# Will this change to a Trainium2 kernel pass its check?

The kernel runs 3 model parts in a row (tinystar, lstm, stablelm) on the 8 cores of one Trainium2 chip. It is written with Tile and Bass and kept as a source tree under src/, which a build step joins into one file. The check builds it, runs it in the instruction-level simulator with the race detector on, and compares the outputs with a reference. The source before the change passes.

## The change

~~~diff
--- a/src/lstm/config.py
+++ b/src/lstm/config.py
@@ -5,5 +5,6 @@
 SKIP = 256
 SOURCE_K = 6
 I, F, G, O = range(4)
-BANKS = ((G, I, F), (O,))
+BANKS = ((G, I), (F,), (O,))
+PAIR = 2
 
--- a/src/lstm/load.py
+++ b/src/lstm/load.py
@@ -10,7 +10,7 @@
     view = k.ins["lstm_w_o"].rearrange("(k p) (c n) -> p k c n", p=P, c=CORES)
     s.load(a.tile("l_w_o")[:], view[:, :, mine, :].rearrange("p k c n -> p k (c n)"))
     view = k.ins["lstm_b_in"].rearrange("(g c n) -> g c n", g=GATES, c=CORES)
-    s.load(a.tile("l_b_in")[:], view[:, mine, :].rearrange("g c n -> c g n"))
+    s.load(a.tile("l_b_in")[:], view[:, mine, :].rearrange("g c n -> g (c n)"))
     s.load(a.tile("l_b_o")[:], k.ins["lstm_b_o"].rearrange("(c n) -> c n", c=CORES)[mine, :])
     s.load(a.tile("l_h0")[:], k.ins["lstm_h0"])
     s.load(a.tile("l_c0")[:], k.ins["lstm_c0"].rearrange("s (c n) -> s c n", c=CORES)[:, mine, :].rearrange("s c n -> s (c n)"))
--- a/src/lstm/plan.py
+++ b/src/lstm/plan.py
@@ -9,7 +9,8 @@
         Span("l_w_in", [P, K, GATES, P], BF16, LOAD, LAST),
         Span("l_w_back", [P, K, GATES, P], BF16, LOAD, LAST),
         Span("l_w_o", [P, K, P], BF16, LOAD, LAST),
-        Span("l_b_in", [1, GATES, P], BF16, LOAD, LAST),
+        Span("l_b_in", [GATES, P], BF16, LOAD, HAND),
+        Span("l_bias", [P, GATES], F32, HAND, LAST),
         Span("l_b_o", [1, P], BF16, LOAD, LAST),
         Span("l_h0", [SEQS, WIDTH], BF16, LOAD, HAND),
         Span("l_c0", [SEQS, P], BF16, LOAD, HAND),
@@ -18,7 +19,7 @@
         Span("l_x_own", [P, ROWS], BF16, HAND, LAST),
         Span("l_y1", [SEQS, STEPS, P], BF16, HAND, LAST),
     ]
-    used = ["l0", "sx"] + [f"l{min(s, STEPS - 1)}" for s in range(2, STEPS + 1)]
+    used = ["l0", "l2"] + [f"l{min(s, STEPS - 1)}" for s in range(2, STEPS + 1)]
     out += [Span(f"l_state{s}", [P, K, SEQS], BF16, HAND, used[s]) for s in range(STEPS + 1)]
     out += [Span(f"l_mine{s}", [P, SEQS], BF16, HAND, LAST) for s in range(2)]
     out += [Span(f"l_cell{s}", [P, SEQS], F32, HAND, LAST) for s in range(2)]
--- a/src/lstm/project.py
+++ b/src/lstm/project.py
@@ -9,7 +9,7 @@
     for i in range(K):
         nc.tensor.matmul(out, lhsT=state[:, i, first : first + count], rhs=a.tile("l_w_o")[:, i, :], start=False, stop=i == K - 1)
 def step_rows(k, s, state):
-    ps = k.arena.bank(2, [SEQS, P])
+    ps = k.arena.bank(3, [SEQS, P])
     rows(k, s, state, ps)
     k.nc.vector.tensor_copy(k.arena.tile("l_y1")[:, s, :], ps[:])
 def buffer(k):
--- a/src/lstm/start.py
+++ b/src/lstm/start.py
@@ -1,6 +1,6 @@
 import concourse.bass as bass
 from src.common.kit import ALU, BF16, CORES
-from src.lstm.config import K, P, SEQS, SKIP, SOURCE_K
+from src.lstm.config import G, GATES, K, P, SEQS, SKIP, SOURCE_K
 from src.tinystar.config import BLOCK, RUN
 def inputs(k, y0T):
     k.exchange.gather("x1", y0T[:, 1].rearrange("p k j -> p (k j)"), "R p f -> S p R f")
@@ -22,8 +22,12 @@
         k.nc.sync.dma_start(out=own[:, 1 + i], in_=a.tile("l_xT2")[:, :, i, mine, :].rearrange("p c k j -> p c (k j)"))
 def state(k):
     a, nc = k.arena, k.nc
-    ps = a.bank(7, [P, K + 1, SEQS], BF16)
+    ps = a.bank(7, [P, K + 2, SEQS], BF16)
     ident = k.consts.ident[:SEQS, :SEQS]
+    nc.tensor.transpose(ps[:, K + 1, 0:GATES], a.tile("l_b_in")[:], k.consts.ident[:GATES, :GATES])
+    bias = a.tile("l_bias")
+    for g in range(GATES):
+        nc.vector.tensor_scalar(out=bias[:, g : g + 1], in0=ps[:, K + 1, g : g + 1], scalar1=1.0 if g == G else 0.5, scalar2=None, op0=ALU.mult)
     for i in range(K):
         nc.tensor.transpose(ps[:, i, :], a.tile("l_h0")[:, i * P : (i + 1) * P], ident)
     nc.tensor.transpose(ps[:, K, :], a.tile("l_c0")[:], ident)
--- a/src/lstm/step.py
+++ b/src/lstm/step.py
@@ -1,37 +1,42 @@
 from src.common.kit import ACT, ALU
-from src.lstm.config import BANKS, F, G, I, K, O, P, SEQS, SOURCE_K
+from src.lstm.config import BANKS, F, G, I, K, O, P, PAIR, SEQS, SOURCE_K
 from src.lstm.start import rows
-def input_part(k, s):
-    nc, a = k.nc, k.arena
-    out = []
+def input_parts(k, s):
+    nc, a, out = k.nc, k.arena, []
     for b, gates in enumerate(BANKS):
-        ps = a.bank(2 * (s % 2) + b, [P, len(gates), SEQS])
+        ps = a.bank(b, [P, len(gates), PAIR * SEQS])
         out.append(ps)
         for n, g in enumerate(gates):
-            nc.tensor.matmul(ps[:, n, :], lhsT=a.tile("l_b_in")[:, g, :], rhs=k.consts.ones[:, :SEQS], start=n == 0, stop=False)
             for i in range(K):
                 at = 0
-                for piece, count in rows(k, i % SOURCE_K, s * SEQS, SEQS):
-                    nc.tensor.matmul(ps[:, n, at : at + count], lhsT=a.tile("l_w_in")[:, i, g, :], rhs=piece, start=False, stop=False)
+                for piece, count in rows(k, i % SOURCE_K, s * SEQS, PAIR * SEQS):
+                    start = n == i == at == 0
+                    nc.tensor.matmul(ps[:, n, at : at + count], lhsT=a.tile("l_w_in")[:, i, g, :], rhs=piece, start=start, stop=False, skip_group_check=True)
                     at += count
     return out
-def state_part(k, banks, state):
+def of_step(ps, s):
+    at = s % PAIR * SEQS
+    return ps[:, :, at : at + SEQS]
+def state_part(k, s, banks, state):
     nc, w = k.nc, k.arena.tile("l_w_back")
     for ps, gates in zip(banks, BANKS):
         for n, g in enumerate(gates):
             for i in range(K):
-                nc.tensor.matmul(ps[:, n, :], lhsT=w[:, i, g, :], rhs=state[:, i, :], start=False, stop=i == K - 1 and g == gates[-1])
+                nc.tensor.matmul(of_step(ps, s)[:, n, :], lhsT=w[:, i, g, :], rhs=state[:, i, :], start=False, stop=False, skip_group_check=True)
 def cell(k, s, banks, twice):
     nc, a = k.nc, k.arena
-    gate = {g: ps[:, n, :] for ps, gates in zip(banks, BANKS) for n, g in enumerate(gates)}
+    gate = {g: of_step(ps, s)[:, n, :] for ps, gates in zip(banks, BANKS) for n, g in enumerate(gates)}
     act, new, mine = a.fresh(f"l_act{s % 2}"), a.fresh(f"l_cell{(s + 1) % 2}"), a.fresh(f"l_mine{s % 2}")
-    g, i, f, o, x, y, t, so = (act[:, n, :] for n in range(8))
-    nc.scalar.activation(out=g, in_=gate[G], func=ACT.Tanh)
-    nc.scalar.activation(out=act[:, 1:3, :], in_=banks[0][:, 1:3, :], func=ACT.Tanh, scale=0.5)
+    x, y, t, so = (act[:, n, :] for n in range(4, 8))
+    def tanh(g):
+        out = act[:, g, :]
+        nc.scalar.activation(out=out, in_=gate[g], func=ACT.Tanh, scale=1.0 if g == G else 0.5, bias=a.tile("l_bias")[:, g : g + 1])
+        return out
+    g, i = tanh(G), tanh(I)
     nc.vector.scalar_tensor_tensor(out=y, in0=i, scalar=1.0, in1=g, op0=ALU.add, op1=ALU.mult)
-    nc.vector.scalar_tensor_tensor(out=x, in0=f, scalar=1.0, in1=twice[:], op0=ALU.add, op1=ALU.mult)
+    nc.vector.scalar_tensor_tensor(out=x, in0=tanh(F), scalar=1.0, in1=twice[:], op0=ALU.add, op1=ALU.mult)
     nc.vector.scalar_tensor_tensor(out=new[:], in0=x, scalar=0.5, in1=y, op0=ALU.mult, op1=ALU.add)
-    nc.scalar.activation(out=o, in_=gate[O], func=ACT.Tanh, scale=0.5)
+    o = tanh(O)
     nc.scalar.activation(out=t, in_=new[:], func=ACT.Tanh, scale=0.5)
     nc.vector.tensor_scalar(out=so, in0=o, scalar1=0.5, scalar2=0.5, op0=ALU.mult, op1=ALU.add)
     nc.vector.tensor_tensor(out=mine[:], in0=so, in1=t, op=ALU.mult)
--- a/src/schedule.py
+++ b/src/schedule.py
@@ -1,15 +1,16 @@
 from src.common import consts, stream
 from src.common.arena import Arena
 from src.common.exchange import Exchange
+from src.common.order import by_hand
 from src.common.stream import Stream
 from src.lstm import load as l_load, plan as l_plan, project as l_project, start as l_start, step as l_step
-from src.lstm.config import STEPS
+from src.lstm.config import PAIR, STEPS
 from src.stablelm import inputs as s_inputs, load as s_load, plan as s_plan, project as s_project, qkv as s_qkv, rope, score, soft, value
-from src.stablelm.config import CHUNKS, EARLY
+from src.stablelm.config import CHUNKS, EARLY, FIRST_VALUES
 from src.tinystar import attend, ffn, finish, load as t_load, plan as t_plan, project as t_project, qkv as t_qkv
 from src.tinystar.config import LAYERS
 STAGES = ["setup"] + [f"t{i}.{s}" for i in range(LAYERS) for s in ("norm", "qkv", "attend", "proj", "ffn")]
-STAGES += ["hand", "l0", "l1", "sx"] + [f"l{s}" for s in range(2, STEPS)] + ["sqkv", "sscore", "ssoft", "svalue", "sproj", "end"]
+STAGES += ["hand"] + [f"l{s}" for s in range(STEPS)] + ["sscore", "ssoft", "svalue", "sproj", "end"]
 def all_spans():
     return consts.spans("setup", "end") + stream.spans("setup", "t1.ffn") + t_plan.spans() + l_plan.spans() + s_plan.spans()
 def flat(tile, lead):
@@ -17,73 +18,106 @@
     return tile[:].rearrange(f"p r {names} -> p r ({names})") if len(tile.shape) > 3 else tile[:]
 def tinystar(k):
     t_load.tokens(k)
-    t_load.weights(k, 0, "qkvo")
+    t_load.weights(k, 0, "kv")
+    t_load.weights(k, 0, "q")
     t_load.vectors(k)
     t_load.mask(k)
     t_load.blanks(k)
-    keys = iter(range(CHUNKS))
     with k.exchange.session({f"kv{i}": k.arena.tile(f"t_kv_all{i}")[:] for i in range(LAYERS)}):
         for layer in range(LAYERS):
             hT = t_qkv.normed(k, layer, "g_a", "b_a", 7)
             every = t_qkv.keys_values(k, layer, hT)
             k.stream.hold(every)
-            t_load.weights(k, layer, "up")
+            for part in ("o", "up"):
+                t_load.weights(k, layer, part)
             qz = t_qkv.queries(k, layer, hT)
-            t_keys, values = t_qkv.spread(k, every)
+            keys, values = t_qkv.spread(k, every)
             if layer == 0:
-                for c in range(EARLY[0]):
-                    s_load.keys(k, next(keys))
+                raw = [s_load.keys(k, c) for c in range(EARLY)]
             else:
                 l_load.weights(k)
-            mixT = attend.attend(k, qz, t_keys, values)
+            mixT = attend.attend(k, qz, keys, values)
             t_load.weights(k, layer, "down")
+            if layer == 0:
+                for part in ("kv", "q"):
+                    t_load.weights(k, 1, part)
+            else:
+                s_load.weights(k)
             t_project.attention_out(k, layer, mixT)
             hT = t_qkv.normed(k, layer, "g_m", "b_m", 5)
+            ffn.ffn(k, layer, hT)
             if layer == 0:
-                t_load.weights(k, 1, "qkvo")
-            else:
-                for c in range(EARLY[1]):
-                    s_load.keys(k, next(keys))
-            ffn.ffn(k, layer, hT)
+                for c in range(EARLY):
+                    s_load.turn(k, c, raw[c])
     return finish.rounded(k)
 def lstm(k, y0T):
     slots = {n: flat(k.arena.tile(f"l_xT{n[1]}"), 2) for n in ("x1", "x2")}
     slots |= {f"state{s}": k.arena.tile(f"l_state{s}")[:] for s in range(1, STEPS + 1)}
     slots |= {"x3": k.arena.tile("s_x")[:]}
-    with k.exchange.session(slots):
+    with k.exchange.session(slots), by_hand(k, "PE", "DVE", "ACT", "POOL"):
         l_start.inputs(k, y0T)
         twice = l_start.state(k)
+        l_start.own_block(k)
         k.stream.hold(slots["x2"])
-        l_start.own_block(k)
-        states = [k.arena.tile("l_state0")[:]]
+        states, between = [k.arena.tile("l_state0")[:]], Between(k)
         for s in range(STEPS):
-            banks = l_step.input_part(k, s)
-            l_step.state_part(k, banks, states[s])
+            if s % PAIR == 0:
+                banks = l_step.input_parts(k, s)
+            l_step.state_part(k, s, banks, states[s])
             mine, twice = l_step.cell(k, s, banks, twice)
             states.append(l_step.spread(k, s, mine))
-            between(k, s, states[s + 1])
-            l_project.step_rows(k, s, states[s + 1])
-            if s == 1:
-                s_inputs.gather(k, states)
-def between(k, s, arrived):
-    k.stream.hold(arrived)
-    if s == 0:
-        s_load.weights(k)
-    if 1 <= s <= CHUNKS - sum(EARLY):
-        s_load.keys(k, sum(EARLY) + s - 1)
-    if s > CHUNKS - sum(EARLY):
-        s_load.values(k, s - CHUNKS + sum(EARLY) - 1)
-def stablelm(k):
-    qkv = s_qkv.qkv(k, s_qkv.normed(k))
-    rope.turn(k, qkv)
-    score.new_key(k, qkv)
-    qd = score.columns(k, qkv)
-    for c in range(STEPS - 1 - CHUNKS + sum(EARLY), CHUNKS):
+            if s > 0:
+                l_project.step_rows(k, s - 1, states[s])
+            between.step(s, states)
+        l_project.step_rows(k, STEPS - 1, states[STEPS])
+    return between
+class Between:
+    def __init__(self, k):
+        self.k, self.raw = k, {}
+    def load(self, chunk):
+        if EARLY <= chunk < CHUNKS:
+            self.raw[chunk] = s_load.keys(self.k, chunk)
+        elif CHUNKS <= chunk < CHUNKS + FIRST_VALUES:
+            s_load.values(self.k, chunk - CHUNKS)
+    def turn(self, chunk):
+        if EARLY <= chunk < CHUNKS:
+            s_load.turn(self.k, chunk, self.raw.pop(chunk))
+    def step(self, s, states):
+        k = self.k
+        if s > 0:
+            k.stream.hold(states[s])
+        self.load(EARLY + s)
+        if s == 2:
+            s_inputs.gather(k, states)
+        if s == 3:
+            self.hT = s_qkv.normed(k)
+        if s == 4:
+            self.ps = s_qkv.start(k)
+        if 4 <= s < 6:
+            s_qkv.products(k, self.ps, self.hT, range(8 * (s - 4), 8 * (s - 3)))
+        if s == 5:
+            self.qkv = s_qkv.rows(k, self.ps)
+            rope.turn(k, self.qkv)
+            score.new_key(k, self.qkv)
+        if s == 6:
+            self.qd, self.ps = score.columns(k, self.qkv), score.start(k)
+        if s >= 6:
+            for c in range(2 * (s - 6), 2 * (s - 5)):
+                score.past(k, self.ps, self.qd, c)
+        self.turn(EARLY + s)
+def stablelm(k, begun):
+    for c in range(4, CHUNKS):
+        score.past(k, begun.ps, begun.qd, c)
+    sT = score.stored(k, begun.ps)
+    for c in range(FIRST_VALUES, CHUNKS):
         s_load.values(k, c)
-    p = soft.softmax(k, score.past(k, qd))
+    p = soft.softmax(k, sT)
     s_load.out_weight(k)
-    new_ps = value.new_part(k, qkv)
-    mixT = value.mix(k, value.past(k, value.columns(k, p)), new_ps)
+    new_ps = value.new_part(k, begun.qkv)
+    pd, ps = value.columns(k, p), value.start(k)
+    for c in range(CHUNKS):
+        value.past(k, ps, pd, c)
+    mixT = value.mix(k, ps, new_ps)
     s_project.output(k, mixT)
 def run(tc, ctx, kit):
     k = kit
@@ -93,10 +127,10 @@
     y0, y0T = tinystar(k)
     s_load.vectors(k)
     score.clear(k)
-    lstm(k, y0T)
+    begun = lstm(k, y0T)
     last = {"y0": finish.buffer(k), "y1": l_project.buffer(k), "y2": k.arena.tile("s_y2_all")[:], "mixT": flat(k.arena.tile("s_mixT_all"), 2)}
     with k.exchange.session(last):
         finish.output(k, y0)
         l_project.output(k)
-        stablelm(k)
+        stablelm(k, begun)
 
--- a/src/stablelm/config.py
+++ b/src/stablelm/config.py
@@ -12,5 +12,6 @@
 CHUNK = 16
 CHUNKS = SEQS // CHUNK
 TURN = 4
-EARLY = (2, 3)
+EARLY = 1
+FIRST_VALUES = 1
 
--- a/src/stablelm/load.py
+++ b/src/stablelm/load.py
@@ -19,9 +19,11 @@
     view = k.ins[f"stablelm_{name}_past"].rearrange("b h (s l) e -> (h s) b (l e)", l=LO)
     return view[:, chunk * CHUNK : (chunk + 1) * CHUNK, :]
 def keys(k, chunk):
-    a = k.arena
-    raw, out = a.fresh(f"s_raw{chunk % 2}"), a.tile(f"s_k{chunk}")
+    raw = k.arena.fresh(f"s_raw{chunk % 2}")
     k.stream.load(raw[:], cache(k, "k", chunk))
+    return raw
+def turn(k, chunk, raw):
+    out = k.arena.tile(f"s_k{chunk}")
     for b in range(0, CHUNK, TURN):
         flat = lambda t: t[:, b : b + TURN, :].rearrange("p b f -> p (b f)").bitcast(U32)
         k.nc.vector.transpose(out=flat(out), in_=flat(raw))
--- a/src/stablelm/plan.py
+++ b/src/stablelm/plan.py
@@ -1,28 +1,28 @@
 from src.common import norm, params
 from src.common.arena import Span
 from src.common.kit import BF16, CORES, F32
-from src.stablelm.config import CHUNK, CHUNKS, EARLY, HALF, HEAD, HI, K, LO, OWN, OWN_WIDTH, P, PAST, ROT, SEQS, WIDTH
+from src.stablelm.config import CHUNK, CHUNKS, EARLY, FIRST_VALUES, HALF, HEAD, HI, K, LO, OWN, OWN_WIDTH, P, PAST, ROT, SEQS, WIDTH
 PARAM_ROWS = 2 * K
 def spans():
-    a, z = "sx", "end"
-    out = norm.spans("s", HALF, a, "sqkv") + params.spans("s", PARAM_ROWS, "hand", "hand", "sqkv")
+    z = "end"
+    out = norm.spans("s", HALF, "l3", "l3") + params.spans("s", PARAM_ROWS, "hand", "hand", "l3")
     out += [
-        Span("s_w_qkv", [P, K, 3 * OWN_WIDTH], BF16, "hand", "sqkv"),
-        Span("s_w_o", [P, K, OWN_WIDTH], BF16, "svalue", z),
-        Span("s_b_qkv", [1, 3 * OWN_WIDTH], BF16, "hand", "sqkv"),
-        Span("s_turn", [P, 2 * ROT], BF16, "hand", "sqkv"),
-        Span("s_x_mine", [P, P], BF16, a, a),
+        Span("s_w_qkv", [P, K, 3 * OWN_WIDTH], BF16, "t1.ffn", "l5"),
+        Span("s_w_o", [P, K, OWN_WIDTH], BF16, "ssoft", z),
+        Span("s_b_qkv", [1, 3 * OWN_WIDTH], BF16, "hand", "l4"),
+        Span("s_turn", [P, 2 * ROT], BF16, "hand", "l5"),
+        Span("s_x_mine", [P, P], BF16, "l2", "l2"),
         Span("s_x", [P, CORES, P], BF16, "hand", z),
-        Span("s_x_own", [P, OWN_WIDTH], BF16, a, z),
-        Span("s_hT", [P, K, P], BF16, "sqkv", "sqkv"),
-        Span("s_qkv", [P, 3 * OWN_WIDTH], F32, "sqkv", "svalue"),
-        Span("s_rot", [P, 4, 2 * OWN, ROT], F32, "sqkv", "sqkv"),
-        Span("s_q", [P, OWN_WIDTH], BF16, "sqkv", "sqkv"),
-        Span("s_prod", [P, OWN_WIDTH], F32, "sqkv", "sqkv"),
+        Span("s_x_own", [P, OWN_WIDTH], BF16, "l2", z),
+        Span("s_hT", [P, K, P], BF16, "l3", "l5"),
+        Span("s_qkv", [P, 3 * OWN_WIDTH], F32, "l5", "svalue"),
+        Span("s_rot", [P, 4, 2 * OWN, ROT], F32, "l5", "l5"),
+        Span("s_q", [P, OWN_WIDTH], BF16, "l6", "l6"),
+        Span("s_prod", [P, OWN_WIDTH], F32, "l5", "l5"),
         Span("s_qd", [P, SEQS, 2, OWN], BF16, "hand", "sscore"),
-        Span("s_new", [P, 8, OWN], F32, "sqkv", "svalue"),
+        Span("s_new", [P, 8, OWN], F32, "l5", "svalue"),
         Span("s_sT", [P, SEQS * OWN], F32, "sscore", "ssoft"),
-        Span("s_p", [P, LO, OWN, HI], BF16, "ssoft", "ssoft"),
+        Span("s_p", [P, LO, OWN, HI], BF16, "ssoft", "svalue"),
         Span("s_e", [P, OWN, LO, HI], F32, "ssoft", "ssoft"),
         Span("s_pd", [P, SEQS, LO, OWN], BF16, "hand", "svalue"),
         Span("s_pv", [P, OWN_WIDTH], BF16, "svalue", "svalue"),
@@ -33,9 +33,9 @@
         Span("s_y2", [P, OWN_WIDTH], BF16, "sproj", z),
         Span("s_y2_all", [P, CORES, OWN_WIDTH], BF16, "l7", z),
     ]
-    first = ["t0.attend"] * EARLY[0] + ["t1.ffn"] * EARLY[1] + ["hand"] * (CHUNKS - sum(EARLY))
-    out += [Span(f"s_k{i}", [P, CHUNK, LO * HEAD], BF16, first[i], "sscore") for i in range(CHUNKS)]
-    out += [Span(f"s_raw{i}", [P, CHUNK, LO * HEAD], BF16, "t0.attend", "l3") for i in range(2)]
-    out += [Span(f"s_v{i}", [P, CHUNK, LO * HEAD], BF16, f"l{4 + i}" if i < 4 else "sscore", "svalue") for i in range(CHUNKS)]
+    come = lambda chunk: "t0.attend" if chunk < EARLY else f"l{chunk - EARLY}"
+    out += [Span(f"s_k{i}", [P, CHUNK, LO * HEAD], BF16, "t0.ffn" if i < EARLY else come(i), "sscore") for i in range(CHUNKS)]
+    out += [Span(f"s_raw{i}", [P, CHUNK, LO * HEAD], BF16, "t0.attend", "l6") for i in range(2)]
+    out += [Span(f"s_v{i}", [P, CHUNK, LO * HEAD], BF16, come(CHUNKS + i) if i < FIRST_VALUES else "sscore", "svalue") for i in range(CHUNKS)]
     return out
 
--- a/src/stablelm/qkv.py
+++ b/src/stablelm/qkv.py
@@ -10,16 +10,19 @@
     hT, p = a.tile("s_hT"), k.params["s"]
     norm.gain_bias(k, hT, ps, p.col("g_a"), p.col("b_a"), K, lambda i: i % KHALF)
     return hT
-def qkv(k, hT):
-    nc, a = k.nc, k.arena
-    w, bias, ps = a.tile("s_w_qkv"), a.tile("s_b_qkv"), a.bank(4, [P, 3 * OWN_WIDTH])
+def start(k):
+    ps, bias = k.arena.bank(4, [P, 3 * OWN_WIDTH]), k.arena.tile("s_b_qkv")
     for lo, hi in CUTS:
-        nc.tensor.matmul(ps[:, lo:hi], lhsT=k.consts.ones[:], rhs=bias[:, lo:hi], start=True, stop=False)
-    for i in range(K):
+        k.nc.tensor.matmul(ps[:, lo:hi], lhsT=k.consts.ones[:], rhs=bias[:, lo:hi], start=True, stop=False)
+    return ps
+def products(k, ps, hT, blocks):
+    w = k.arena.tile("s_w_qkv")
+    for i in blocks:
         for lo, hi in CUTS:
-            nc.tensor.matmul(ps[:, lo:hi], lhsT=hT[:, i, :], rhs=w[:, i, lo:hi], start=False, stop=i == K - 1)
-    out = a.tile("s_qkv")
+            k.nc.tensor.matmul(ps[:, lo:hi], lhsT=hT[:, i, :], rhs=w[:, i, lo:hi], start=False, stop=i == K - 1)
+def rows(k, ps):
+    out = k.arena.tile("s_qkv")
     for lo, hi in CUTS:
-        nc.vector.tensor_copy(out[:, lo:hi], ps[:, lo:hi])
+        k.nc.vector.tensor_copy(out[:, lo:hi], ps[:, lo:hi])
     return out
 
--- a/src/stablelm/score.py
+++ b/src/stablelm/score.py
@@ -20,15 +20,16 @@
         rows = slice(PAIR * h, PAIR * (h + 1))
         nc.vector.tensor_copy(qd[rows, :, :, h], ps[rows].rearrange("p two b -> p b two"))
     return qd
-def past(k, qd):
-    nc, a = k.nc, k.arena
-    ps, sT = a.bank(7, [P, SEQS, OWN]), a.tile("s_sT")
-    for c in range(CHUNKS):
-        keys = a.tile(f"s_k{c}")[:].rearrange("p b (l two) -> p b two l", two=2)
-        for b in range(CHUNK):
-            s = c * CHUNK + b
-            for par in range(2):
-                nc.tensor.matmul(ps[:, s, :], lhsT=keys[:, b, par, :], rhs=qd[:, s, par, :], start=par == 0, stop=par == 1)
-    nc.vector.tensor_copy(sT[:].rearrange("p (b h) -> p b h", h=OWN), ps[:])
+def start(k):
+    return k.arena.bank(7, [P, SEQS, OWN])
+def past(k, ps, qd, chunk):
+    keys = k.arena.tile(f"s_k{chunk}")[:].rearrange("p b (l two) -> p b two l", two=2)
+    for b in range(CHUNK):
+        s = chunk * CHUNK + b
+        for par in range(2):
+            k.nc.tensor.matmul(ps[:, s, :], lhsT=keys[:, b, par, :], rhs=qd[:, s, par, :], start=par == 0, stop=par == 1)
+def stored(k, ps):
+    sT = k.arena.tile("s_sT")
+    k.nc.vector.tensor_copy(sT[:].rearrange("p (b h) -> p b h", h=OWN), ps[:])
     return sT
 
--- a/src/stablelm/value.py
+++ b/src/stablelm/value.py
@@ -20,17 +20,15 @@
     for n in range(2):
         nc.tensor.transpose(ps[:, n, :], pv[:, n * P : (n + 1) * P], k.consts.ident[:])
     return ps
-def past(k, pd):
-    nc, a = k.nc, k.arena
-    ps = a.bank(4, [P, SEQS, 2, OWN])
-    for c in range(CHUNKS):
-        v = a.tile(f"s_v{c}")
-        for b in range(CHUNK):
-            s = c * CHUNK + b
-            for pair in range(LO // 2):
-                cols = slice(2 * pair, 2 * pair + 2)
-                nc.tensor.matmul(ps[:, s], lhsT=v[:, b, pair * P : (pair + 1) * P], rhs=pd[:, s, cols, :], start=pair == 0, stop=pair == 1)
-    return ps
+def start(k):
+    return k.arena.bank(4, [P, SEQS, 2, OWN])
+def past(k, ps, pd, chunk):
+    v = k.arena.tile(f"s_v{chunk}")
+    for b in range(CHUNK):
+        s = chunk * CHUNK + b
+        for pair in range(LO // 2):
+            cols = slice(2 * pair, 2 * pair + 2)
+            k.nc.tensor.matmul(ps[:, s], lhsT=v[:, b, pair * P : (pair + 1) * P], rhs=pd[:, s, cols, :], start=pair == 0, stop=pair == 1)
 def mix(k, past_ps, new_ps):
     nc, a = k.nc, k.arena
     odd, half, mine = a.tile("s_odd"), a.tile("s_mix_half"), a.tile("s_mixT")
--- a/src/tinystar/load.py
+++ b/src/tinystar/load.py
@@ -36,11 +36,11 @@
     w = lambda name: k.ins[f"tinystar_w_{name}"][layer]
     by_k = lambda ap: ap.rearrange("(k p) n -> p k n", p=P)
     s = k.stream
-    if part == "qkvo":
+    if part == "kv":
         s.ring(f"kv{layer}", [P, KW, P], [(slice(0, HEAD), by_k(w("k"))), (slice(HEAD, P), by_k(w("v")))])
-        for name in ("q", "o"):
-            for half in range(2):
-                s.ring(f"{name}{layer}{half}", [P, KW // 2, WIDTH], by_k(w(name))[:, half * KW // 2 : (half + 1) * KW // 2, :])
+    if part in ("q", "o"):
+        for half in range(2):
+            s.ring(f"{part}{layer}{half}", [P, KW // 2, WIDTH], by_k(w(part))[:, half * KW // 2 : (half + 1) * KW // 2, :])
     if part == "up":
         for i in range(HIDDEN // UP_COLS):
             s.ring(f"up{layer}{i}", [P, KW, UP_COLS], by_k(w("up"))[:, :, i * UP_COLS : (i + 1) * UP_COLS])
~~~

## Review

The diff moves l_project.step_rows from bank(2) to bank(3), gives the LSTM gates banks 0 to 2 for two steps, uses banks 4 to 7 inside the LSTM, and wraps the LSTM in by_hand. Which lines of src/ name a bank, and where are bank, fresh, tile and by_hand defined?

~~~text
$ grep -rnE 'bank\(|def (bank|fresh|tile|by_hand|gather|hold|load|ring|session)|by_hand' src
src/main.py:10:def tile_stack_tinystar_lstm_stablelm_kernel(tc, ins, outs):
src/tinystar/mix.py:9:    bank = a.bank(6 + pair % 2, [P, 512])
src/tinystar/project.py:19:    ps = k.arena.bank(0, [P, WIDTH])
src/tinystar/finish.py:8:    ps = a.bank(5, [P, WIDTH], BF16)
src/tinystar/ffn.py:9:    rows = a.bank(6, [P, WIDTH])
src/tinystar/ffn.py:13:        ps = a.bank(c % 4, [P, per, P])
src/tinystar/attend.py:2:from src.common.order import by_hand
src/tinystar/attend.py:8:        ps = k.arena.bank(3 * (pair % 2) + b, [128, cols])
src/tinystar/attend.py:25:    with by_hand(k, "PE", "DVE", "ACT", "POOL"):
src/tinystar/qkv.py:7:    ps = a.bank(bank, [P, WIDTH], BF16)
src/tinystar/qkv.py:16:    ps = a.bank(2, [P, P])
src/tinystar/qkv.py:25:    ps = a.bank(0, [P, KW, P])
src/tinystar/qkv.py:44:    ps = a.bank(3, [P, BLOCKS, CHUNKS, HEAD], BF16)
src/common/params.py:21:        ps = a.bank(bank, [P, total], BF16)
src/common/arena.py:50:    def tile(self, name):
src/common/arena.py:55:    def fresh(self, name, shape=None, dtype=None):
src/common/arena.py:62:    def bank(self, number, shape, dtype=mybir.dt.float32):
src/common/stream.py:11:    def hold(self, arrived):
src/common/stream.py:13:    def load(self, out, src):
src/common/stream.py:18:    def ring(self, name, shape, src):
src/common/order.py:3:def by_hand(k, *names):
src/common/exchange.py:8:    def session(self, slots):
src/common/exchange.py:13:    def gather(self, name, mine, pattern="R p f -> S p R f"):
src/lstm/step.py:8:        ps = a.bank(2 * (s % 2) + b, [P, len(gates), SEQS])
src/lstm/start.py:25:    ps = a.bank(7, [P, K + 1, SEQS], BF16)
src/lstm/project.py:12:    ps = k.arena.bank(2, [SEQS, P])
src/build.py:158:def load(name):
src/stablelm/soft.py:6:    ps, new, e, p = a.bank(4, [P, OWN, PAST]), a.tile("s_new"), a.tile("s_e"), a.tile("s_p")
src/stablelm/score.py:15:    ps = a.bank(6, [P, 2, SEQS], BF16)
src/stablelm/score.py:25:    ps, sT = a.bank(7, [P, SEQS, OWN]), a.tile("s_sT")
src/stablelm/inputs.py:6:def gather(k, states):
src/stablelm/inputs.py:8:    ps = a.bank(3, [P, P])
src/stablelm/project.py:5:    ps, w = a.bank(4, [P, OWN_WIDTH]), a.tile("s_w_o")
src/stablelm/value.py:6:    ps, pd = a.bank(7, [P, LO, SEQS], BF16), a.tile("s_pd")
src/stablelm/value.py:19:    ps = a.bank(6, [P, 2, SEQS], BF16)
src/stablelm/value.py:25:    ps = a.bank(4, [P, SEQS, 2, OWN])
src/stablelm/qkv.py:8:    ps = a.bank(6, [P, HALF], BF16)
src/stablelm/qkv.py:15:    w, bias, ps = a.tile("s_w_qkv"), a.tile("s_b_qkv"), a.bank(4, [P, 3 * OWN_WIDTH])
~~~

The grep listed the banks: s_inputs.gather also takes bank 3 (src/stablelm/inputs.py line 8), and the definitions of bank, fresh and tile lie in src/common/arena.py from line 50. Open hazards: shared banks, span overlaps, by_hand engine order, stream holds. How does the arena place spans, and what happens when a bank or a tile is taken again?

~~~text
$ cat -n src/common/arena.py | sed -n '1,75p'
1	import random
2	import concourse.bass as bass
3	from concourse import mybir
4	SBUF_LIMIT = 190 * 1024
5	BANK_BYTES = 2048
6	ALIGN = 64
7	WIDTH = {mybir.dt.float32: 4, mybir.dt.int32: 4, mybir.dt.uint32: 4, mybir.dt.bfloat16: 2}
8	def per_partition(shape, dtype):
9	    n = WIDTH[dtype]
10	    for d in shape[1:]:
11	        n *= d
12	    return n
13	class Span:
14	    def __init__(self, name, shape, dtype, first, last, at=None):
15	        self.name, self.shape, self.dtype = name, list(shape), dtype
16	        self.first, self.last, self.at = first, last, at
17	        self.bytes = -(-per_partition(shape, dtype) // ALIGN) * ALIGN
18	def lay(order, live):
19	    done, found = [], {}
20	    for s in order:
21	        a, b = live[s.name]
22	        at = s.at or 0
23	        for lo, hi in sorted((found[o.name], found[o.name] + o.bytes) for o in done if live[o.name][0] <= b and a <= live[o.name][1]):
24	            if at + s.bytes <= lo:
25	                break
26	            assert s.at is None or hi <= at, f"{s.name} is pinned on used bytes"
27	            at = max(at, hi)
28	        found[s.name] = at
29	        done.append(s)
30	    return found, max(found[s.name] + s.bytes for s in order)
31	def place(spans, stages):
32	    index = {s: i for i, s in enumerate(stages)}
33	    live = {s.name: (index[s.first], index[s.last]) for s in spans}
34	    shake, best = random.Random(1), None
35	    for n in range(400):
36	        weight = {s.name: s.bytes * shake.uniform(1 - n / 400, 1) for s in spans}
37	        found, top = lay(sorted(spans, key=lambda s: (s.at is None, -weight[s.name], live[s.name][0])), live)
38	        best = min(best or (top, found), (top, found), key=lambda x: x[0])
39	        if best[0] <= SBUF_LIMIT:
40	            return best[1]
41	    raise AssertionError(f"the plan takes {best[0]} bytes of a partition, {SBUF_LIMIT} are there")
42	class Arena:
43	    def __init__(self, tc, ctx, spans, stages):
44	        assert len({s.name for s in spans}) == len(spans), "two spans share a name"
45	        self.spans = {s.name: s for s in spans}
46	        self.offsets = place(spans, stages)
47	        self.sbuf = ctx.enter_context(tc.tile_pool(name="arena", bufs=1))
48	        self.psum = ctx.enter_context(tc.tile_pool(name="banks", bufs=1, space=bass.MemoryType.PSUM))
49	        self.made, self.count = {}, 0
50	    def tile(self, name):
51	        if name not in self.made:
52	            s = self.spans[name]
53	            self.made[name] = self.sbuf.tile(s.shape, s.dtype, name=name, tag=name, offset=self.offsets[name])
54	        return self.made[name]
55	    def fresh(self, name, shape=None, dtype=None):
56	        s = self.spans[name]
57	        self.count += 1
58	        shape, dtype = shape or s.shape, dtype or s.dtype
59	        assert per_partition(shape, dtype) <= s.bytes, f"{name}: {shape} does not fit"
60	        label = f"{name}_{self.count}"
61	        return self.sbuf.tile(list(shape), dtype, name=label, tag=label, offset=self.offsets[name])
62	    def bank(self, number, shape, dtype=mybir.dt.float32):
63	        self.count += 1
64	        n = per_partition(shape, dtype)
65	        assert number * BANK_BYTES + n <= 8 * BANK_BYTES
66	        label = f"bank{number}_{self.count}"
67	        return self.psum.tile(list(shape), dtype, name=label, tag=label, offset=number * BANK_BYTES)
~~~

The grep placed the bank of step_rows at src/lstm/project.py line 12, where the diff changes bank 2 to bank 3. What do rows and step_rows read and write, and with which start and stop flags do they leave the bank?

~~~text
$ cat -n src/lstm/project.py | sed -n '1,30p'
1	from src.common.kit import BF16, CORES
2	from src.lstm.config import K, P, SEQS, STEPS
3	def rows(k, s, state, ps, first=0, count=SEQS, at=0):
4	    nc, a = k.nc, k.arena
5	    out = ps[at : at + count, :]
6	    nc.tensor.matmul(out, lhsT=k.consts.ones[:, :count], rhs=a.tile("l_b_o")[:], start=True, stop=False)
7	    x = a.tile("l_x_own")[:, s * SEQS + first : s * SEQS + first + count]
8	    nc.tensor.matmul(out, lhsT=x, rhs=k.consts.ident[:], start=False, stop=False)
9	    for i in range(K):
10	        nc.tensor.matmul(out, lhsT=state[:, i, first : first + count], rhs=a.tile("l_w_o")[:, i, :], start=False, stop=i == K - 1)
11	def step_rows(k, s, state):
12	    ps = k.arena.bank(2, [SEQS, P])
13	    rows(k, s, state, ps)
14	    k.nc.vector.tensor_copy(k.arena.tile("l_y1")[:, s, :], ps[:])
15	def buffer(k):
16	    return k.nc.dram_tensor("y1_all", [CORES, SEQS, STEPS * P], BF16)[:, :, :]
17	def output(k):
18	    every = k.exchange.gather("y1", k.arena.tile("l_y1")[:].rearrange("p s n -> p (s n)"), "R p f -> S R p f")
19	    view = k.outs[1].rearrange("(s p) (c n) -> s c p n", p=SEQS, n=P)
20	    for s in range(STEPS):
21	        k.nc.sync.dma_start(out=view[s], in_=every[:, :, s * P : (s + 1) * P])
~~~

arena.py lines 50 to 67 place every tile by its span and every bank by number; project.py lines 3 to 14 write a [SEQS, P] tile in a bank and copy it out. The schedule hunk now calls s_load.weights before attention_out while the span s_w_qkv starts at t1.ffn. Which tinystar spans in plan.py end in t1.attend, t1.proj or t1.ffn?

~~~text
$ cat -n src/tinystar/plan.py | sed -n '1,60p'
1	from src.common import norm, params
2	from src.common.arena import Span
3	from src.common.kit import BF16, CORES, F32
4	from src.tinystar import grid, peak
5	from src.tinystar.config import BLOCKS, CHUNKS, KH, KW, LAYERS, P, RUN, WIDTH
6	from src.tinystar.mix import SUMMED
7	FIRST, LAST, END = "t0.norm", "t1.ffn", "hand"
8	PARAM_ROWS = 5 * LAYERS * KW + LAYERS * KH + LAYERS
9	def spans():
10	    a, z = "setup", LAST
11	    out = norm.spans("t", WIDTH, FIRST, z) + params.spans("t", PARAM_ROWS, a, "t0.norm", z)
12	    out += [
13	        Span("t_x_in", [P, WIDTH], BF16, a, "t0.norm"),
14	        Span("t_x", [P, WIDTH], F32, a, END),
15	        Span("t_core", [P, 1], F32, a, a),
16	        Span("t_order", [P, CHUNKS, RUN], F32, a, a),
17	        Span("t_mask", [P, CHUNKS, RUN], BF16, a, z),
18	        Span("t_bias", [1, 2 * LAYERS * WIDTH], BF16, a, z),
19	        Span("t_hT", [P, KW, P], BF16, FIRST, z),
20	        Span("t_qz", [P, KW, 2, P], BF16, a, z),
21	        Span("t_kv", [P, P], BF16, FIRST, z),
22	        Span("t_keys", [P, BLOCKS, CHUNKS, P], BF16, FIRST, z),
23	        Span("t_vT", [P, BLOCKS, CHUNKS, P], BF16, FIRST, z),
24	        Span("t_values", [P, BLOCKS, CHUNKS, SUMMED], BF16, a, z),
25	        Span("t_mixT", [P, KW, P], BF16, FIRST, z),
26	        Span("t_hidT", [P, KH, P], BF16, FIRST, z),
27	        Span("t_y0", [P, WIDTH], BF16, END, "l7"),
28	        Span("t_y0T", [P, BLOCKS, KW, RUN], BF16, END, END),
29	    ]
30	    out += [Span(f"t_kv_all{i}", [P, CORES, P], BF16, a, f"t{i}.attend") for i in range(LAYERS)]
31	    for i in range(2):
32	        out += [Span(f"t_p{i}", [P, grid.TOTAL], BF16, FIRST, z), Span(f"t_recip{i}", [P, 2], F32, FIRST, z), Span(f"t_mix{i}", [P, P], BF16, FIRST, z)]
33	    out += peak.spans(FIRST, z)
34	    return out
~~~

The first grep placed hold, load and ring in src/common/stream.py lines 11 to 18, and the diff reorders the loads that pass through them. On which queue do the loads run, how does a hold delay them, and how are ring slots of the stream reused?

~~~text
$ cat -n src/common/stream.py | sed -n '1,50p'
1	from src.common.arena import Span
2	from src.common.kit import BF16
3	SLOTS, SLOT_ELEMS = 10, 3072
4	def spans(first, last):
5	    return [Span(f"ring{i}", [128, SLOT_ELEMS], BF16, first, last) for i in range(SLOTS)]
6	def corner(ap):
7	    return ap[(slice(0, 1),) * len(ap.shape)]
8	class Stream:
9	    def __init__(self, k):
10	        self.k, self.next, self.live, self.gate = k, 0, {}, None
11	    def hold(self, arrived):
12	        self.gate = arrived
13	    def load(self, out, src):
14	        if self.gate is not None:
15	            self.k.nc.gpsimd.tensor_copy(out=corner(out), in_=corner(self.gate))
16	            self.gate = None
17	        self.k.nc.sync.dma_start(out=out, in_=src)
18	    def ring(self, name, shape, src):
19	        tile = self.k.arena.fresh(f"ring{self.next % SLOTS}", shape, BF16)
20	        self.next += 1
21	        for cols, part in src if isinstance(src, list) else [(None, src)]:
22	            self.load(tile[:] if cols is None else tile[:, :, cols], part)
23	        self.live[name] = tile
24	    def take(self, name):
25	        return self.live.pop(name)
~~~

plan.py showed t_mixT, t_hT and t_recip spans all ending at t1.ffn, so s_w_qkv from t1.ffn cannot share their bytes; only t_kv_all1 ends at t1.attend. stream.py showed loads on nc.sync, gated by one gpsimd copy. How does Exchange, named in the schedule hunk, order its sends, waits and clears?

~~~text
$ cat -n src/common/exchange.py | sed -n '1,70p'
1	from contextlib import contextmanager
2	from src.common.kit import CORES
3	GROUPS = [list(range(CORES))]
4	class Exchange:
5	    def __init__(self, k):
6	        self.k, self.cc, self.slots = k, None, {}
7	    @contextmanager
8	    def session(self, slots):
9	        with self.k.tc.collective(replica_groups=GROUPS, shared_outs=list(slots.values()), sems=len(slots)) as cc:
10	            self.cc, self.slots = cc, {n: (ap, sem) for (n, ap), sem in zip(slots.items(), cc.sems)}
11	            yield
12	        self.cc, self.slots = None, {}
13	    def gather(self, name, mine, pattern="R p f -> S p R f"):
14	        out, sem = self.slots[name]
15	        inc = self.cc.remote_dma_broadcast_einops(out, mine, remote_sem=sem, repeat=pattern)
16	        self.cc.wait_inc(sem, inc, acquire=[out])
17	        return out
~~~

exchange.py was asked for its semaphores; the other half of the queue question is by_hand, which the first grep placed at src/common/order.py line 3 and which the diff puts around the LSTM. Which order does by_hand fix on the engines named there, and does it leave the SP queue to the scheduler?

~~~text
$ cat -n src/common/order.py | sed -n '1,30p'
1	from concourse import mybir
2	ENGINES = {"PE": mybir.EngineType.PE, "DVE": mybir.EngineType.DVE, "ACT": mybir.EngineType.Activation, "POOL": mybir.EngineType.Pool, "SP": mybir.EngineType.SP}
3	def by_hand(k, *names):
4	    return k.tc.manual_schedule(engines={ENGINES[n] for n in names})
~~~

exchange.py gives each slot its own semaphore and one wait per gather; order.py names the engines of by_hand, and SP stays out of the LSTM's list. Open: s_load.weights now runs before attention_out, while s_b_qkv and s_turn start only at the stage hand. Which tiles does s_load.weights load, and which does s_load.vectors?

~~~text
$ cat -n src/stablelm/load.py | sed -n '1,40p'
1	from src.common.kit import U32
2	from src.common.params import Params
3	from src.stablelm.config import CHUNK, K, LO, OWN_WIDTH, P, ROT, TURN
4	def vectors(k):
5	    rows = lambda name: k.ins[f"stablelm_{name}"].rearrange("(n p) -> n p", p=P)
6	    k.params["s"] = Params(k, "s", [(n, K, [(rows(n), 0, 0)]) for n in ("g_a", "b_a")], bank=6)
7	    a, s = k.arena, k.stream
8	    for i, name in enumerate("qkv"):
9	        s.load(a.tile("s_b_qkv")[:, i * OWN_WIDTH : (i + 1) * OWN_WIDTH], k.ins[f"stablelm_b_{name}"].unsqueeze(0))
10	    for i, name in enumerate(("cos", "sin")):
11	        s.load(a.tile("s_turn")[:, i * ROT : (i + 1) * ROT], k.ins[f"stablelm_{name}"].to_broadcast([P, ROT]))
12	def weights(k):
13	    for i, name in enumerate("qkv"):
14	        src = k.ins[f"stablelm_w_{name}"].rearrange("(k p) n -> p k n", p=P)
15	        k.stream.load(k.arena.tile("s_w_qkv")[:, :, i * OWN_WIDTH : (i + 1) * OWN_WIDTH], src)
16	def out_weight(k):
17	    k.stream.load(k.arena.tile("s_w_o")[:], k.ins["stablelm_w_o"].rearrange("(k p) n -> p k n", p=P))
18	def cache(k, name, chunk):
19	    view = k.ins[f"stablelm_{name}_past"].rearrange("b h (s l) e -> (h s) b (l e)", l=LO)
20	    return view[:, chunk * CHUNK : (chunk + 1) * CHUNK, :]
21	def keys(k, chunk):
22	    a = k.arena
23	    raw, out = a.fresh(f"s_raw{chunk % 2}"), a.tile(f"s_k{chunk}")
24	    k.stream.load(raw[:], cache(k, "k", chunk))
25	    for b in range(0, CHUNK, TURN):
26	        flat = lambda t: t[:, b : b + TURN, :].rearrange("p b f -> p (b f)").bitcast(U32)
27	        k.nc.vector.transpose(out=flat(out), in_=flat(raw))
28	def values(k, chunk):
29	    k.stream.load(k.arena.tile(f"s_v{chunk}")[:], cache(k, "v", chunk))
~~~

load.py lines 12 to 15 show s_load.weights writes s_w_qkv alone; s_b_qkv and s_turn are loaded by vectors, after tinystar, so that span hazard is closed apart from t_kv_all1. Next the diff's rows, own_block and state: does rows cut a 2-step request correctly, and what do own_block and state touch?

~~~text
$ cat -n src/lstm/start.py | sed -n '1,50p'
1	import concourse.bass as bass
2	from src.common.kit import ALU, BF16, CORES
3	from src.lstm.config import K, P, SEQS, SKIP, SOURCE_K
4	from src.tinystar.config import BLOCK, RUN
5	def inputs(k, y0T):
6	    k.exchange.gather("x1", y0T[:, 1].rearrange("p k j -> p (k j)"), "R p f -> S p R f")
7	    k.exchange.gather("x2", y0T[:, 2:4].rearrange("p i k j -> p (i k j)"), "R p f -> S p R f")
8	def rows(k, i, first, count):
9	    a, out = k.arena, []
10	    while count:
11	        block, at = divmod(first, BLOCK)
12	        n = min(count, BLOCK - at)
13	        tile = a.tile("l_xT1")[:, :, i, :] if block == 0 else a.tile("l_xT2")[:, :, block - 1, i, :]
14	        out.append((tile[:, at // RUN : (at + n) // RUN, :], n))
15	        first, count = first + n, count - n
16	    return out
17	def own_block(k):
18	    a, mine = k.arena, bass.ds(k.pid % SOURCE_K, 1)
19	    own = a.tile("l_x_own")[:].rearrange("p (i c j) -> p i c j", c=CORES, j=RUN)
20	    k.nc.sync.dma_start(out=own[:, 0], in_=a.tile("l_xT1")[:, :, mine, :].rearrange("p c k j -> p c (k j)"))
21	    for i in range(2):
22	        k.nc.sync.dma_start(out=own[:, 1 + i], in_=a.tile("l_xT2")[:, :, i, mine, :].rearrange("p c k j -> p c (k j)"))
23	def state(k):
24	    a, nc = k.arena, k.nc
25	    ps = a.bank(7, [P, K + 1, SEQS], BF16)
26	    ident = k.consts.ident[:SEQS, :SEQS]
27	    for i in range(K):
28	        nc.tensor.transpose(ps[:, i, :], a.tile("l_h0")[:, i * P : (i + 1) * P], ident)
29	    nc.tensor.transpose(ps[:, K, :], a.tile("l_c0")[:], ident)
30	    nc.vector.tensor_copy(a.tile("l_state0")[:], ps[:, 0:K, :])
31	    cell = a.fresh("l_cell0")
32	    nc.vector.tensor_scalar(out=cell[:], in0=ps[:, K, :], scalar1=2.0, scalar2=None, op0=ALU.mult)
33	    return cell
~~~

start.py lines 8 to 16 cut a request at block ends, so a pair gets at most two pieces and state puts the bias in row K+1 of bank 7. Open in the gate banks: one start per bank, no stop, skip_group_check, and a read midway. What do docs/ say about start, stop and that flag?

~~~text
$ grep -rnE 'skip_group_check|pending.?zero|zero.?region|accumulation group|has_written' docs
(library or docs, not printed)
~~~

docs/trainium-docs/memories/02-psum.md, lines 126 to 226, say a start clears the written-bits, not data, of the whole bank on the 32-partition quadrants that the matmul writes, and the flag silences the group lint; a later piece without start overwrites where the bit is clear and adds where it is set. Open: do src/stablelm's users of states, s_q, s_prod, s_turn and s_x_own fit the new spans and the order l2 to l6?

~~~text
$ grep -rnE 'states|s_q"|s_prod"|s_x_own"|s_x_mine"|s_turn"|s_rot"|s_hT"|"s_x"|s_new"|rows\(|gather\(|CUTS|^(SEQS|CHUNK|LO|HI|OWN|HEAD|PAST|SECOND|WIDTH|OWN_WIDTH|K)\b' src/stablelm
src/stablelm/soft.py:6:    ps, new, e, p = a.bank(4, [P, OWN, PAST]), a.tile("s_new"), a.tile("s_e"), a.tile("s_p")
src/stablelm/config.py:2:SEQS, WIDTH, HEADS, HEAD, PAST = 128, 2048, 32, 64, 128
src/stablelm/config.py:4:K, KHALF = WIDTH // P, HALF // P
src/stablelm/config.py:5:OWN = HEADS // 8
src/stablelm/config.py:6:OWN_WIDTH = OWN * HEAD
src/stablelm/config.py:7:LO = 4
src/stablelm/config.py:8:HI = PAST // LO
src/stablelm/config.py:12:CHUNK = 16
src/stablelm/score.py:8:    prod = a.tile("s_prod")
src/stablelm/score.py:10:    nc.vector.tensor_reduce(out=a.tile("s_new")[:, 0, :], in_=prod[:].rearrange("p (h e) -> p h e", e=HEAD), axis=AX.X, op=ALU.add)
src/stablelm/score.py:13:    q, qd = a.tile("s_q"), a.tile("s_qd")
src/stablelm/inputs.py:6:def gather(k, states):
src/stablelm/inputs.py:9:    project.rows(k, 0, states[1], ps)
src/stablelm/inputs.py:10:    project.rows(k, 1, states[2], ps, 0, P - LSTM_SEQS, LSTM_SEQS)
src/stablelm/inputs.py:11:    mine = a.tile("s_x_mine")
src/stablelm/inputs.py:13:    every = k.exchange.gather("x3", mine[:])
src/stablelm/inputs.py:16:    nc.sync.dma_start(out=a.tile("s_x_own")[:], in_=src.rearrange("p c f -> p (c f)"))
src/stablelm/project.py:9:    nc.vector.tensor_tensor(out=mine[:], in0=ps[:], in1=a.tile("s_x_own")[:], op=ALU.add)
src/stablelm/project.py:10:    every = k.exchange.gather("y2", mine[:])
src/stablelm/rope.py:7:    spread = lambda at: a.tile("s_turn")[:, at : at + ROT].unsqueeze(1).to_broadcast([P, 2 * OWN, ROT])
src/stablelm/rope.py:8:    cos, sin, t = spread(0), spread(ROT), a.tile("s_rot")
src/stablelm/plan.py:13:        Span("s_turn", [P, 2 * ROT], BF16, "hand", "sqkv"),
src/stablelm/plan.py:14:        Span("s_x_mine", [P, P], BF16, a, a),
src/stablelm/plan.py:15:        Span("s_x", [P, CORES, P], BF16, "hand", z),
src/stablelm/plan.py:16:        Span("s_x_own", [P, OWN_WIDTH], BF16, a, z),
src/stablelm/plan.py:17:        Span("s_hT", [P, K, P], BF16, "sqkv", "sqkv"),
src/stablelm/plan.py:19:        Span("s_rot", [P, 4, 2 * OWN, ROT], F32, "sqkv", "sqkv"),
src/stablelm/plan.py:20:        Span("s_q", [P, OWN_WIDTH], BF16, "sqkv", "sqkv"),
src/stablelm/plan.py:21:        Span("s_prod", [P, OWN_WIDTH], F32, "sqkv", "sqkv"),
src/stablelm/plan.py:23:        Span("s_new", [P, 8, OWN], F32, "sqkv", "svalue"),
src/stablelm/value.py:17:    share = a.tile("s_new")[:, WEIGHT, :].unsqueeze(2).to_broadcast([P, OWN, HEAD])
src/stablelm/value.py:42:    return k.exchange.gather("mixT", mine[:].rearrange("p n s -> p (n s)")).rearrange("p c (n s) -> p c n s", n=2)
src/stablelm/load.py:6:    k.params["s"] = Params(k, "s", [(n, K, [(rows(n), 0, 0)]) for n in ("g_a", "b_a")], bank=6)
src/stablelm/load.py:11:        s.load(a.tile("s_turn")[:, i * ROT : (i + 1) * ROT], k.ins[f"stablelm_{name}"].to_broadcast([P, ROT]))
src/stablelm/qkv.py:4:CUTS = ((0, 512), (512, 3 * OWN_WIDTH))
src/stablelm/qkv.py:7:    unit = norm.centre(k, "s", a.tile("s_x")[:].rearrange("p c f -> p (c f)"), HALF, EPS, 512)
src/stablelm/qkv.py:10:    hT, p = a.tile("s_hT"), k.params["s"]
src/stablelm/qkv.py:16:    for lo, hi in CUTS:
src/stablelm/qkv.py:19:        for lo, hi in CUTS:
src/stablelm/qkv.py:22:    for lo, hi in CUTS:
~~~

inputs.py lines 9 and 10 take states[1] and states[2], live through l2 under the new used list; s_q, s_prod and s_turn fit their stages in the lines printed. The last look goes to the plan file of the hunk for l_bias: do l_act, l_xT1, l_xT2, l_x_own and l_y1 live as long as the delayed step_rows and the pair banks need?

~~~text
$ cat -n src/lstm/plan.py | sed -n '1,35p'
1	from src.common import params
2	from src.common.arena import Span
3	from src.common.kit import BF16, CORES, F32
4	from src.tinystar.config import RUN
5	from src.lstm.config import GATES, K, P, ROWS, SEQS, SOURCE_K, STEPS, WIDTH
6	LOAD, HAND, LAST = "t1.attend", "hand", "l7"
7	def spans():
8	    out = [
9	        Span("l_w_in", [P, K, GATES, P], BF16, LOAD, LAST),
10	        Span("l_w_back", [P, K, GATES, P], BF16, LOAD, LAST),
11	        Span("l_w_o", [P, K, P], BF16, LOAD, LAST),
12	        Span("l_b_in", [1, GATES, P], BF16, LOAD, LAST),
13	        Span("l_b_o", [1, P], BF16, LOAD, LAST),
14	        Span("l_h0", [SEQS, WIDTH], BF16, LOAD, HAND),
15	        Span("l_c0", [SEQS, P], BF16, LOAD, HAND),
16	        Span("l_xT1", [P, CORES, SOURCE_K, RUN], BF16, HAND, LAST),
17	        Span("l_xT2", [P, CORES, 2, SOURCE_K, RUN], BF16, HAND, LAST),
18	        Span("l_x_own", [P, ROWS], BF16, HAND, LAST),
19	        Span("l_y1", [SEQS, STEPS, P], BF16, HAND, LAST),
20	    ]
21	    used = ["l0", "sx"] + [f"l{min(s, STEPS - 1)}" for s in range(2, STEPS + 1)]
22	    out += [Span(f"l_state{s}", [P, K, SEQS], BF16, HAND, used[s]) for s in range(STEPS + 1)]
23	    out += [Span(f"l_mine{s}", [P, SEQS], BF16, HAND, LAST) for s in range(2)]
24	    out += [Span(f"l_cell{s}", [P, SEQS], F32, HAND, LAST) for s in range(2)]
25	    out += [Span(f"l_act{s}", [P, 8, SEQS], F32, HAND, LAST) for s in range(2)]
26	    return out
~~~

src/lstm/plan.py keeps l_xT1, l_xT2, l_x_own, l_y1 and l_act through l7, which covers the delayed step_rows and both halves of a pair. Not opened: the rest of the collective's code and ffn's ring takes. Does the check confirm that neither the gate banks, the early weights nor the queues fail?

## Verdict

1. The change projects two LSTM steps at once into banks 0 to 2, moves step_rows to bank 3, and runs stablelm's qkv and the scores of chunks 0 to 3 inside the LSTM.
2. Banks: step_rows formerly used bank 2 beside gates in 0 to 3. Now inputs.gather shares bank 3 (inputs.py line 8), but each user copies out before the next in program order. qkv takes 4 and 5 from l4 to l5; scores hold 7 from l6. The bank grep shows no clash.
3. Gate sums weigh most. The gate matmuls write all P partitions, where by the PSUM page a start clears the whole bank's written-bits, so one start serves both steps; skip_group_check covers the missing stop. rows (start.py 8-16) cuts pairs correctly. Bias now enters tanh, halved with its scale.
4. Early s_w_qkv: load.py 12-15 writes that tile alone. Of the spans printed in tinystar/plan.py, t_kv_all1 alone ends at t1.attend, and spread consumes it first; session exit was not opened, likely harmless.
5. Lifetimes: states[1] and states[2] last through l2 (inputs.py 9-10); l_xT1, l_xT2, l_x_own, l_y1 and l_act reach l7; raw slots alternate, and Between.step turns each key chunk in the step that loads it.
6. Order: each hold of Between.step gates the next load by a Pool copy (stream.py 13-17) on a state already gathered. Program order on the four engines gives no cycle in the lines read; semaphores stay one per gather.
7. Ring demand at the new peak is likely unchanged; ffn's takes stay open, weighed as low. Verdict: passes.

Forecast: passes.

## The check

~~~text
tile_stack_tinystar_lstm_stablelm.py: 38 modules, 1127 lines
Relative error of output 0 in the simulator: 4.510e-03
Relative error of output 1 in the simulator: 4.787e-03
Relative error of output 2 in the simulator: 5.890e-03
1 passed
~~~

## What the pass rests on

The check passed with errors near 0.005, so the forecast held. The bank of step_rows is the buffer choice to remove: bank 2 holds the O gates of both steps of a pair. What does lib/concourse/tile.py do when a new tile takes an offset where an older tile still has later uses?

~~~text
$ grep -rnE 'offset|overlap|tile slot|release' lib/concourse/tile.py
(library or docs, not printed)
~~~

What do the pages in docs/ say of two tiles at one offset, of the release of a tile and of a later access to the older one?

~~~text
$ grep -rnE '(tile slot|overlapping (tiles|slots|offset)|same offset|offset=|after (it|its|the) .*releas|released tile|use.after.release)' docs
(library or docs, not printed)
~~~

The grep pointed to docs/trainium-docs/programming-models/02-tile.md, section Tile offsets, from line 48: an overlapping tile's first write waits for tiles written earlier. What does that section say happens to an older tile that is used again afterwards?

~~~text
$ cat -n docs/trainium-docs/programming-models/02-tile.md | sed -n '44,68p'
(library or docs, not printed)
~~~

The page 02-tile.md says at line 48 that a first write to overlapping bytes waits for the last use of the earlier tile there. With step_rows back on bank 2, under the program order of by_hand on PE, does the build refuse the kernel?

Bank 3 keeps step_rows off the O gate's bank 2, which one tile holds for both steps of a pair. On bank 2, step_rows for step 1, emitted in step 2, must wait for the last use of that O tile, which is tanh(O) in step 3. by_hand keeps PE in program order, and that use needs state_part of step 3, which stands behind step_rows on PE. The scheduler should find that each waits on the other and report a deadlock at the build.

~~~diff
--- a/src/lstm/project.py
+++ b/src/lstm/project.py
@@ -9,7 +9,7 @@
     for i in range(K):
         nc.tensor.matmul(out, lhsT=state[:, i, first : first + count], rhs=a.tile("l_w_o")[:, i, :], start=False, stop=i == K - 1)
 def step_rows(k, s, state):
-    ps = k.arena.bank(3, [SEQS, P])
+    ps = k.arena.bank(2, [SEQS, P])
     rows(k, s, state, ps)
     k.nc.vector.tensor_copy(k.arena.tile("l_y1")[:, s, :], ps[:])
 def buffer(k):
~~~

The build stops with a deadlock from Tile's scheduler naming a tile slot of a bank2 tile; PE is stuck at the first matmul of step_rows in step 2, and the 8 cores never run.

~~~text
tile_stack_tinystar_lstm_stablelm.py: 38 modules, 1127 lines
E   concourse.bass_interp.DeadlockException: Deadlock detected!
E   Tile s_v4_2933 (needed by I-2934, InstDMACopy from src/common/stream.py:17) is waiting for a slot of tag 's_v4' (without tag= or offset=, a tile's tag is its name) of pool 'arena' (bufs=1); live tiles on the bytes of that tag's free slots: l_w_in_1046.
E   Tile s_v5_2935 (needed by I-2936, InstDMACopy from src/common/stream.py:17) is waiting for a slot of tag 's_v5' (without tag= or offset=, a tile's tag is its name) of pool 'arena' (bufs=1); live tiles on the bytes of that tag's free slots: l_w_back_1051.
E   Tile s_v1_2927 (needed by I-2928, InstDMACopy from src/common/stream.py:17) is waiting for a slot of tag 's_v1' (without tag= or offset=, a tile's tag is its name) of pool 'arena' (bufs=1); live tiles on the bytes of that tag's free slots: s_w_qkv_1448.
E   Tile bank2_219_2066 (needed by I-2067, InstMatmult from src/lstm/project.py:6) is waiting for a slot of tag 'bank2_219' (without tag= or offset=, a tile's tag is its name) of pool 'banks' (bufs=1); live tiles on the bytes of that tag's free slots: bank2_215_2002.
E   If tiles on the same bytes must be live at the same time, give one of them other bytes, for example with offset= or a larger ring window.
Core 0 deadlocked waiting for tile slot s_v4_2933 (space=SB, bytes=1048576, tag=Some("s_v4_arena_97")) in I-2934
Core 0 deadlocked waiting for tile slot s_v5_2935 (space=SB, bytes=1048576, tag=Some("s_v5_arena_97")) in I-2936
Core 0 deadlocked waiting for tile slot s_v1_2927 (space=SB, bytes=1048576, tag=Some("s_v1_arena_97")) in I-2928
Core 0 deadlocked waiting for tile slot bank2_219_2066 (space=PSUM, bytes=262144, tag=Some("bank2_219_banks_100")) in I-2067
(cores stuck: [0]; every core's waits and its program are in check.log)
1 failed
~~~

## Why

The changed LSTM keeps one gate tile in each of banks 0 to 2 for two steps, and src/lstm/project.py puts step_rows in bank 3; that version passed. With only that line set back to bank 2, Tile's scheduler reported a deadlock at the build: bank2_219, needed by the matmul at line 6, waited for the live tile bank2_215. By the arena's count that fits a pair's O tile, three fresh tiles of cell, then step_rows; likely the pair is steps 2 and 3, whose step 3 matmuls stand behind step_rows on PE under by_hand. The runs do not isolate the early s_w_qkv load, the new spans, the bias inside tanh or the single start per bank.

In these runs, step_rows passed on a bank whose earlier tile had its last use ahead of it in program order, and deadlocked under by_hand on one whose earlier tile still had uses behind it.

Read before the verdict: src/common/arena.py:1-75, src/lstm/project.py:1-30, src/tinystar/plan.py:1-60, src/common/stream.py:1-50, src/common/exchange.py:1-70, src/common/order.py:1-30, src/stablelm/load.py:1-40, src/lstm/start.py:1-50, src/lstm/plan.py:1-35.
